# Will this change to a Trainium2 kernel pass its check?

The kernel runs 3 model parts in a row (bitnet, griffin, tinyllama) on the 8 cores of one Trainium2 chip. It is written with Tile and Bass and kept as a source tree under src/, which a build step joins into one file. The check builds it, runs it in the instruction-level simulator with the race detector on, and compares the outputs with a reference. The source before the change passes.

## The change

~~~diff
--- a/src/griffin/gates.py
+++ b/src/griffin/gates.py
@@ -23,32 +23,28 @@
         nc.scalar.activation(t["keep"], t["tr"], AF.Exp, scale=c, bias=c)
         nc.vector.scalar_tensor_tensor(t["minus"], t["keep"], -1.0, t["keep"], op0=OP.mult, op1=OP.mult)
         nc.vector.tensor_scalar(t["left"], t["minus"], 1.0, FLOOR, op0=OP.add, op1=OP.max)
-    def root(self):
-        self.k.nc.scalar.activation(self.t["root"], self.t["left"], AF.Sqrt)
-    def feed(self, psi, u):
+    def gate(self, psi, u):
         nc, t, i = self.k.nc, self.t, self.i
-        nc.vector.scalar_tensor_tensor(t["g1"], t["root"], 0.5, u, op0=OP.mult, op1=OP.mult)
         nc.scalar.activation(t["ti"], psi, AF.Tanh, scale=0.5, bias=self.half[:, 2 + i : 3 + i])
-        nc.vector.scalar_tensor_tensor(t["feed"], t["ti"], 1.0, t["g1"], op0=OP.add, op1=OP.mult)
+        nc.vector.scalar_tensor_tensor(t["g1"], t["ti"], 1.0, u, op0=OP.add, op1=OP.mult)
     def trail(self, out):
-        self.k.nc.vector.tensor_tensor_scan(out, self.t["keep"], self.t["feed"], 0.0, op0=OP.mult, op1=OP.add)
+        nc, t = self.k.nc, self.t
+        nc.scalar.activation(t["root"], t["left"], AF.Sqrt)
+        nc.vector.scalar_tensor_tensor(t["feed"], t["g1"], 0.5, t["root"], op0=OP.mult, op1=OP.mult)
+        nc.vector.tensor_tensor_scan(out, t["keep"], t["feed"], 0.0, op0=OP.mult, op1=OP.add)
 def recurrence(k, ex, gathered, chunks, wr, wi, u, side, prepared):
     (first, rest), mine = chunk_sources(chunks), k.tile("g_z_mine")
-    outputs = [Output(k.arena.bank("ri")[:, 0:T], w, c) for w in (wr, wi) for c in OWN_COLUMNS]
-    gates = [Gates(k, i, prepared) for i in range(2)]
-    for out in outputs[:2]:
+    outputs = [[Output(k.arena.bank("ri")[:, 0:T], w, c) for w in (wr, wi)] for c in OWN_COLUMNS]
+    for out in outputs[0]:
         out.add(k, first, False)
-    for n in range(2):
-        outputs[n].add(k, rest, True)
-        gates[n].keep(outputs[n].view)
-    for gate in gates:
-        gate.root()
-    load_table(k, 1, AF.Gelu_apprx_tanh)
-    for i in range(2):
-        outputs[2 + i].add(k, first + rest, True)
-        gates[i].feed(outputs[2 + i].view, u[i])
-        trail = k.tile(f"g_trail{i}")
-        gates[i].trail(trail[:])
+    for i, (keep, gate) in enumerate(outputs):
+        gates, trail = Gates(k, i, prepared), k.tile(f"g_trail{i}")
+        keep.add(k, first + rest if i else rest, True)
+        gates.keep(keep.view)
+        gate.add(k, first + rest if i else rest, True)
+        gates.gate(gate.view, u[i])
+        gates.trail(trail[:])
+        load_table(k, 1 + i, AF.Gelu_apprx_tanh if i else AF.Exp)
         k.nc.vector.tensor_tensor(mine[:, i, :], trail[:], side[i][:], op=OP.mult)
         ex.gather(gathered[i][:], mine[:, i, :])
 
--- a/src/griffin/layer.py
+++ b/src/griffin/layer.py
@@ -10,8 +10,7 @@
     w, x = k.stream, [y0[:, i, :] for i in range(2)]
     u, z = ([k.tile(f"g_{n}{i}") for i in range(2)] for n in "uz")
     keep_warm(k, 2.5)
-    for tiles, engine in ((range(10), "dve"), (range(10, 16), "act")):
-        branches.gain_weights(k, w["g_wu"], tiles, engine)
+    branches.gain_weights(k, w["g_wu"], range(8, 16), "dve")
     branches.gain_weights(k, w["g_wy"], range(8), "act")
     with exchange(k, u) as ex:
         rstd = Rstd(k, "g_n1", handover.rows, D)
--- a/src/griffin/plan.py
+++ b/src/griffin/plan.py
@@ -14,7 +14,7 @@
     *weight_plan("g_wd", 32, OWN, 2, 5, 10),
     ("g_rate", [P, 2], F32, 3, 7),
     ("g_half_b", [P, 4], F32, 3, 7),
-    *[(f"g_table{i}", [P, 1], F32, 6, 9) for i in range(2)],
+    *[(f"g_table{i}", [P, 1], F32, 6, 9) for i in range(3)],
     *[(f"g_sq{i}", [P, T], BF, 5, 6) for i in TWO],
     *[(f"g_x{i}", [P, 8, 1, T], BF, 5, 8) for i in TWO],
     ("g_row", [1, T], F32, 5, 6),
--- a/src/windows.py
+++ b/src/windows.py
@@ -1,13 +1,13 @@
 START, AFTER_MIX, IN_UP, IN_DOWN, IN_BRANCHES, IN_GATES, IN_OUT, IN_UP2, IN_PROJECT = range(9)
 WINDOWS = [
     ["b_wk", "b_wv", "b_wq", "b_wo"],
-    ["b_wg:4"],
-    ["b_wg:1", "b_wu", "b_wd"],
-    ["g_wu", "g_wy:1"],
-    ["g_wy:1", "g_wr"],
-    ["g_wi", "g_wo", "g_wg:2"],
-    ["g_wg:2"],
-    ["g_wup", "g_wd"],
+    ["b_wg"],
+    ["b_wu", "g_wu:1", "b_wd"],
+    ["g_wu:1", "g_wy:1"],
+    ["g_wy:1", "g_wr", "g_wi:1"],
+    ["g_wi:1", "g_wg:3", "g_wo"],
+    ["g_wg:1", "g_wup:1"],
+    ["g_wup:3", "g_wd"],
     ["t_wk", "t_wv", "t_wq", "t_kp_raw", "t_vp_raw", "t_wo", "b_ws"],
 ]
 LANDED = range(IN_UP, len(WINDOWS))
~~~

## Review

The change reorders the recurrence gates, alters the weight windows, the gain tiles of g_wu and the table tiles. This listing is to show which files the source tree holds.

~~~text
$ wc -l src/*
    1 src/NAME
   39 src/banks.py
   28 src/bitnet/angles.py
   58 src/bitnet/attend.py
   22 src/bitnet/config.py
   64 src/bitnet/embed.py
   76 src/bitnet/ffn.py
  104 src/bitnet/layer.py
   79 src/bitnet/plan.py
   33 src/bitnet/qkv.py
   30 src/bitnet/result.py
   30 src/bitnet/shared.py
   56 src/bitnet/weights.py
   37 src/bitnet/wo.py
  206 src/build.py
   43 src/common/arena.py
   14 src/common/base.py
   30 src/common/consts.py
   58 src/common/exchange.py
   19 src/common/gated.py
   19 src/common/handover.py
   26 src/common/kernel.py
   24 src/common/linear.py
   55 src/common/norms.py
    9 src/common/outputs.py
   12 src/common/rope.py
   30 src/common/section.py
    6 src/common/softmax.py
   71 src/common/stream.py
   16 src/common/transpose.py
   43 src/common/vectors.py
   11 src/common/warm.py
   54 src/griffin/branches.py
   15 src/griffin/config.py
   57 src/griffin/ffn.py
   53 src/griffin/gates.py
   43 src/griffin/layer.py
   46 src/griffin/plan.py
   17 src/griffin/result.py
   11 src/griffin/weights.py
   22 src/inputs.py
    5 src/main.py
   54 src/schedule.py
   15 src/tinyllama/angles.py
   80 src/tinyllama/attend.py
   25 src/tinyllama/cache.py
   13 src/tinyllama/config.py
   13 src/tinyllama/layer.py
   38 src/tinyllama/plan.py
   46 src/tinyllama/qkv.py
   17 src/tinyllama/weights.py
   27 src/tinyllama/wo.py
   13 src/windows.py
 2013 total
~~~

The listing shows 53 paths with src/griffin/gates.py at 53 lines. This read is to show the whole of gates.py: what do the gates read and write, and through which outputs?

~~~text
$ cat -n src/griffin/gates.py | sed -n '1,53p'
1	from src.common.base import AF, OP
2	from src.common.linear import Output
3	from src.griffin.config import OWN_COLUMNS, T, chunk_sources
4	FLOOR = 2.0**-100
5	def prepare(k):
6	    nc = k.nc
7	    rate, half = k.tile("g_rate"), k.tile("g_half_b")
8	    nc.scalar.activation(rate[:], k.vectors.both("griffin_rate"), AF.Softplus)
9	    nc.vector.tensor_scalar(rate[:], rate[:], -4.0, None, op0=OP.mult)
10	    for n, name in enumerate(("griffin_b_r", "griffin_b_i")):
11	        nc.vector.tensor_scalar(half[:, 2 * n : 2 * n + 2], k.vectors.both(name), 0.5, None, op0=OP.mult)
12	    return rate, half
13	def load_table(k, n, func):
14	    out = k.tile(f"g_table{n}")
15	    k.nc.scalar.activation(out[:], k.consts.ones32[:, 0:1], func)
16	class Gates:
17	    def __init__(self, k, i, prepared):
18	        self.k, self.i, (self.rate, self.half) = k, i, prepared
19	        self.t = {n: k.tile(f"g_{n}{i}")[:] for n in ("tr", "ti", "keep", "minus", "left", "root", "g1", "feed")}
20	    def keep(self, psr):
21	        nc, t, c, i = self.k.nc, self.t, self.rate[:, self.i : self.i + 1], self.i
22	        nc.scalar.activation(t["tr"], psr, AF.Tanh, scale=0.5, bias=self.half[:, i : i + 1])
23	        nc.scalar.activation(t["keep"], t["tr"], AF.Exp, scale=c, bias=c)
24	        nc.vector.scalar_tensor_tensor(t["minus"], t["keep"], -1.0, t["keep"], op0=OP.mult, op1=OP.mult)
25	        nc.vector.tensor_scalar(t["left"], t["minus"], 1.0, FLOOR, op0=OP.add, op1=OP.max)
26	    def root(self):
27	        self.k.nc.scalar.activation(self.t["root"], self.t["left"], AF.Sqrt)
28	    def feed(self, psi, u):
29	        nc, t, i = self.k.nc, self.t, self.i
30	        nc.vector.scalar_tensor_tensor(t["g1"], t["root"], 0.5, u, op0=OP.mult, op1=OP.mult)
31	        nc.scalar.activation(t["ti"], psi, AF.Tanh, scale=0.5, bias=self.half[:, 2 + i : 3 + i])
32	        nc.vector.scalar_tensor_tensor(t["feed"], t["ti"], 1.0, t["g1"], op0=OP.add, op1=OP.mult)
33	    def trail(self, out):
34	        self.k.nc.vector.tensor_tensor_scan(out, self.t["keep"], self.t["feed"], 0.0, op0=OP.mult, op1=OP.add)
35	def recurrence(k, ex, gathered, chunks, wr, wi, u, side, prepared):
36	    (first, rest), mine = chunk_sources(chunks), k.tile("g_z_mine")
37	    outputs = [Output(k.arena.bank("ri")[:, 0:T], w, c) for w in (wr, wi) for c in OWN_COLUMNS]
38	    gates = [Gates(k, i, prepared) for i in range(2)]
39	    for out in outputs[:2]:
40	        out.add(k, first, False)
41	    for n in range(2):
42	        outputs[n].add(k, rest, True)
43	        gates[n].keep(outputs[n].view)
44	    for gate in gates:
45	        gate.root()
46	    load_table(k, 1, AF.Gelu_apprx_tanh)
47	    for i in range(2):
48	        outputs[2 + i].add(k, first + rest, True)
49	        gates[i].feed(outputs[2 + i].view, u[i])
50	        trail = k.tile(f"g_trail{i}")
51	        gates[i].trail(trail[:])
52	        k.nc.vector.tensor_tensor(mine[:, i, :], trail[:], side[i][:], op=OP.mult)
53	        ex.gather(gathered[i][:], mine[:, i, :])
~~~

The listing shows src/griffin/plan.py at 46 lines. This read is to show which lifetimes and shapes the gate tiles, g_wu and the tables have in the plan.

~~~text
$ cat -n src/griffin/plan.py | sed -n '1,46p'
1	from src.common.base import BF, F32, P
2	from src.common.norms import rstd_plan
3	from src.common.stream import weight_plan
4	from src.griffin.config import OWN, OWN_HIDDEN, T
5	TWO, FOUR = range(2), range(4)
6	PLAN = [
7	    *weight_plan("g_wu", 16, OWN, 2, 2, 6),
8	    *weight_plan("g_wy", 16, OWN, 2, 2, 6),
9	    *weight_plan("g_wr", 16, OWN, 2, 3, 7),
10	    *weight_plan("g_wi", 16, OWN, 2, 3, 7),
11	    *weight_plan("g_wo", 16, OWN, 2, 3, 8),
12	    *weight_plan("g_wg", 16, OWN_HIDDEN, 4, 4, 9),
13	    *weight_plan("g_wup", 16, OWN_HIDDEN, 4, 5, 9),
14	    *weight_plan("g_wd", 32, OWN, 2, 5, 10),
15	    ("g_rate", [P, 2], F32, 3, 7),
16	    ("g_half_b", [P, 4], F32, 3, 7),
17	    *[(f"g_table{i}", [P, 1], F32, 6, 9) for i in range(2)],
18	    *[(f"g_sq{i}", [P, T], BF, 5, 6) for i in TWO],
19	    *[(f"g_x{i}", [P, 8, 1, T], BF, 5, 8) for i in TWO],
20	    ("g_row", [1, T], F32, 5, 6),
21	    ("g_rows", [8, T], F32, 5, 6),
22	    *rstd_plan("g_n1", T, 6, 6),
23	    *[(f"g_side_in{i}", [P, T], F32, 6, 6) for i in TWO],
24	    *[(f"g_side{i}", [P, T], F32, 6, 7) for i in TWO],
25	    ("g_bias", [P, 2], F32, 3, 6),
26	    *[(f"g_wide{i}", [P, T + 3], F32, 3, 6) for i in TWO],
27	    *[(f"g_conv{i}_{j}", [P, T], F32, 6, 7) for i in TWO for j in FOUR],
28	    ("g_u_mine", [P, 2, T], BF, 6, 7),
29	    *[(f"g_u{i}", [P, 8, 1, T], BF, 6, 7) for i in TWO],
30	    *[(f"g_{n}{i}", [P, T], F32, 7, 7) for i in TWO for n in ("tr", "ti", "keep", "minus", "left", "root", "g1", "feed", "trail")],
31	    ("g_z_mine", [P, 2, T], BF, 6, 8),
32	    *[(f"g_z{i}", [P, 8, 1, T], BF, 6, 8) for i in TWO],
33	    *[(f"g_x1_{i}", [P, T], F32, 8, 10) for i in TWO],
34	    *[(f"g_x1_mine{i}", [P, T], BF, 8, 9) for i in TWO],
35	    *[(f"g_sq1_{i}", [P, T], BF, 8, 8) for i in TWO],
36	    *[(f"g_x1g{i}", [P, 8, 1, T], BF, 8, 9) for i in TWO],
37	    ("g_row1", [1, T], F32, 8, 9),
38	    ("g_rows1", [8, T], F32, 8, 9),
39	    *rstd_plan("g_n2", T, 9, 9),
40	    *[(f"g_h_{n}{i}", [P, T], F32, 9, 9) for n in "abc" for i in FOUR],
41	    *[(f"g_hid_mine{i}", [P, T], BF, 9, 10) for i in FOUR],
42	    *[(f"g_hid{i}", [P, 8, 1, T], BF, 9, 10) for i in FOUR],
43	    ("g_y", [P, 2, T], BF, 10, 12),
44	    ("g_y_mine", [P, 2, OWN], BF, 11, 12),
45	    ("g_y_all", [P, 8, 2, OWN], BF, 11, 13),
46	]
~~~

The listing shows src/common/stream.py at 71 lines. This read is to show how WINDOWS entries with a suffix such as :1 or :4 become weight loads, and what waits guard them.

~~~text
$ cat -n src/common/stream.py | sed -n '1,71p'
1	from src.common.base import BF, P
2	from src.common.exchange import reads_gathered
3	RING = 24
4	def weight_plan(name, tiles, columns, parts, born, dies):
5	    return [(f"{name}_{i}", [P, n, columns], BF, born, dies) for i, (_, n) in enumerate(cut(tiles, parts))]
6	def landed_plan(windows):
7	    return [(f"landed{n}", [1, 8], BF, 0, 99) for n in windows]
8	def cut(tiles, parts):
9	    step = -(-tiles // parts)
10	    return [(first, min(step, tiles - first)) for first in range(0, tiles, step)]
11	class Weight:
12	    def __init__(self, tiles, step):
13	        self.tiles, self.step = tiles, step
14	    def __call__(self, tile, columns=slice(None)):
15	        return self.tiles[tile // self.step][:, tile % self.step, columns]
16	class Stream:
17	    def __init__(self, k, loads, windows):
18	        self.k, self.done, self.count = k, {}, 0
19	        self.sems = [k.tc.alloc_semaphore(f"stream{i}") for i in range(RING)]
20	        self.loads, self.windows = dict(loads), windows
21	        assert set(self.loads) == {n.partition(":")[0] for w in windows for n in w}
22	    def issue(self, tile, pairs, reads=(), queue=None):
23	        k, sem = self.k, self.sems[self.count % RING]
24	        self.count += 1
25	        with k.tc.tile_critical(name=f"load{self.count}", done={(sem, 16 * len(pairs)): [t[:] for t in (tile, *reads)]}):
26	            for out, in_ in pairs:
27	                (queue or k.nc.sync).dma_start(out=out, in_=in_).then_inc(sem, 16)
28	    def load(self, item):
29	        name, _, count = item.partition(":")
30	        makers = self.loads[name](self.k)
31	        weight = self.done.setdefault(name, Weight([], 0))
32	        first = len(weight.tiles)
33	        for i in range(first, first + int(count) if count else len(makers)):
34	            tile = self.k.tile(f"{name}_{i}")
35	            self.issue(tile, makers[i](tile))
36	            weight.tiles.append(tile)
37	            weight.step = weight.tiles[0].shape[1]
38	    def window(self, n, after=None, sent=None):
39	        if sent is not None:
40	            tile = self.k.arena.made[sent]
41	            at = (slice(0, 1), *[0] * (len(tile.shape) - 2), slice(0, 8))
42	            source = self.k.zeros if tile.dtype == BF else self.k.consts.ones32
43	            self.k.nc.sync.dma_start(out=tile[at], in_=source[0:1, 0:8])
44	        if after is not None:
45	            tile = self.k.tile(f"landed{n}")
46	            reads_gathered(self.k, self.k.nc.sync.dma_start(out=tile[:], in_=after[0:1, 0:8]))
47	        for item in self.windows[n]:
48	            self.load(item)
49	    def __getitem__(self, name: str):
50	        return self.done[name]
51	def by_rows(pieces, parts, pattern="(k p) c -> p k c", **sizes):
52	    views = [(at, v.rearrange(pattern, **(sizes or dict(p=P))), v.shape[1]) for at, v in pieces]
53	    def part(first, n):
54	        return lambda tile: [(tile[:, :, at : at + width], v[:, first : first + n, :]) for at, v, width in views]
55	    return [part(first, n) for first, n in cut(views[0][1].shape[1], parts)]
56	def sliced(weight, parts):
57	    return lambda k: by_rows([(0, k.ins[weight][:, :])], parts)
58	def grouped(weight, group, parts, run=None):
59	    def load_short(k):
60	        view = k.ins[weight].rearrange("(r p i) c -> i p r c", p=P, i=group)
61	        def part(first, n):
62	            at = [(i, slice(c, c + run)) for i in range(group) for c in range(0, view.shape[3], run)]
63	            return lambda tile: [(tile[:, i::group, c], view[i, :, first : first + n, c]) for i, c in at]
64	        return [part(first, n) for first, n in cut(view.shape[2], parts)]
65	    def load(k):
66	        view = k.ins[weight].rearrange("(r p i) c -> p r (i c)", p=P, i=group)
67	        ranks = view.shape[1]
68	        def part(first, n):
69	            return lambda tile: [(tile[:].rearrange("p (r i) c -> p r (i c)", i=group), view[:, first : first + n])]
70	        return [part(first, n) for first, n in cut(ranks, parts)]
71	    return load_short if run else load
~~~

The listing shows src/griffin/layer.py at 43 lines. This read is to show the order of branches, gates and gain weights in the griffin layer.

~~~text
$ cat -n src/griffin/layer.py | sed -n '1,43p'
1	from src.common.base import AF
2	from src.common.exchange import exchange
3	from src.common.handover import HandOver
4	from src.common.norms import Rstd
5	from src.common.warm import keep_warm
6	from src.griffin import branches, ffn, gates
7	from src.griffin.config import D
8	from src.windows import IN_GATES, IN_OUT, IN_PROJECT, IN_UP2
9	def run(k, y0, handover, rates, conv, last_output, send_next):
10	    w, x = k.stream, [y0[:, i, :] for i in range(2)]
11	    u, z = ([k.tile(f"g_{n}{i}") for i in range(2)] for n in "uz")
12	    keep_warm(k, 2.5)
13	    for tiles, engine in ((range(10), "dve"), (range(10, 16), "act")):
14	        branches.gain_weights(k, w["g_wu"], tiles, engine)
15	    branches.gain_weights(k, w["g_wy"], range(8), "act")
16	    with exchange(k, u) as ex:
17	        rstd = Rstd(k, "g_n1", handover.rows, D)
18	        own_u, side = branches.branches(k, ex, u, handover.chunks, rstd, w["g_wu"], w["g_wy"], conv)
19	    w.window(IN_GATES, u[0][:, 0, 0, :])
20	    gates.load_table(k, 0, AF.Exp)
21	    with exchange(k, [*z, last_output.tails]) as ex:
22	        last_output.send(ex)
23	        last_output.turn(0)
24	        gates.recurrence(k, ex, z, u, w["g_wr"], w["g_wi"], own_u, side, rates)
25	    w.window(IN_OUT, z[0][:, 0, 0, :])
26	    last_output.turn(1)
27	    keep_warm(k, 2.0)
28	    handover = HandOver(k, ("g_sq1_", "g_x1g", "g_row1", "g_rows1"), 2)
29	    with exchange(k, handover.outs) as ex:
30	        x1 = ffn.output_projection(k, ex, handover, z, w["g_wo"], x)
31	    w.window(IN_UP2, handover.chunks[0][:, 0, 0, :])
32	    hidden = [k.tile(f"g_hid{i}") for i in range(4)]
33	    keep_warm(k, 3.0)
34	    with exchange(k, hidden) as ex:
35	        started = ffn.start_up(k, handover.chunks, Rstd(k, "g_n2", handover.rows, D), w["g_wg"], w["g_wup"])
36	        ffn.finish_up(k, ex, hidden, handover.chunks, started, w["g_wup"])
37	    w.window(IN_PROJECT, hidden[2][:, 0, 0, :])
38	    gathered = k.tile("t_x")
39	    keep_warm(k, 3.0)
40	    with exchange(k, [gathered]) as ex:
41	        y = ffn.down(k, hidden, w["g_wd"], x1)
42	        send_next(ex, gathered, y)
43	    return y, gathered
~~~

The listing shows src/griffin/branches.py at 54 lines. This read is to show what gain_weights does to the tiles it is given and which tiles the change leaves out.

~~~text
$ cat -n src/griffin/branches.py | sed -n '1,54p'
1	from src.common.base import AF, OP, P
2	from src.common.linear import Output
3	from src.griffin.config import OWN_COLUMNS, T, chunk_sources
4	def prepare(k):
5	    v, bias, total = k.nc.vector, k.vectors.both("griffin_b_u"), k.tile("g_bias")
6	    wide = [k.tile(f"g_wide{i}") for i in range(2)]
7	    v.tensor_tensor(total[:], k.vectors.both("griffin_taps0"), k.vectors.both("griffin_taps1"), op=OP.add)
8	    for j in (2, 3):
9	        v.tensor_tensor(total[:], total[:], k.vectors.both(f"griffin_taps{j}"), op=OP.add)
10	    v.tensor_tensor(total[:], total[:], bias, op=OP.mult)
11	    for i in range(2):
12	        v.tensor_scalar(wide[i][:, 0:3], k.vectors("griffin_b_u", i).to_broadcast([P, 3]), -1.0, None, op0=OP.mult)
13	    return total, wide
14	def gain_weights(k, weights, tiles, engine):
15	    for tile in tiles:
16	        view, gain = weights(tile), k.vectors(f"griffin_g_a{tile // 2}", tile % 2)
17	        if engine == "act":
18	            k.nc.scalar.activation(view, view, AF.Copy, scale=gain)
19	        else:
20	            k.nc.vector.tensor_scalar(view, view, gain, None, op0=OP.mult)
21	def convolve(k, i, wide, total, mine):
22	    v, acc = k.nc.vector, [k.tile(f"g_conv{i}_{j}") for j in range(4)]
23	    tap = lambda j: k.vectors(f"griffin_taps{j}", i)
24	    v.tensor_scalar(acc[0][:], wide[:, 0:T], tap(0), total[:, i : i + 1], op0=OP.mult, op1=OP.add)
25	    for j in (1, 2):
26	        v.scalar_tensor_tensor(acc[j][:], wide[:, j : j + T], tap(j), acc[j - 1][:], op0=OP.mult, op1=OP.add)
27	    def last(out):
28	        v.scalar_tensor_tensor(out, wide[:, 3 : 3 + T], tap(3), acc[2][:], op0=OP.mult, op1=OP.add)
29	        return out
30	    last(mine)
31	    return lambda: last(acc[3][:])
32	def branches(k, ex, gathered, chunks, rstd, wu, wy, prepared):
33	    nc, (first, rest) = k.nc, chunk_sources(chunks)
34	    outputs = [Output(k.arena.bank("uy")[:, 0:T], w, OWN_COLUMNS[i]) for w in (wu, wy) for i in range(2)]
35	    total, wide = prepared
36	    for out in outputs[:2]:
37	        out.add(k, first, False)
38	    outputs[0].add(k, rest, True)
39	    rstd.totals()
40	    outputs[1].add(k, rest, True)
41	    r, own, side, mine = rstd.spread(), [], [], k.tile("g_u_mine")
42	    for i in range(2):
43	        nc.vector.tensor_tensor(wide[i][:, 3 : 3 + T], outputs[i].view, r[:], op=OP.mult)
44	        own.append(convolve(k, i, wide[i], total, mine[:, i, :]))
45	        ex.gather(gathered[i][:], mine[:, i, :])
46	    own = [make() for make in own]
47	    gain_weights(k, wy, range(8, 16), "act")
48	    for i in range(2):
49	        outputs[2 + i].add(k, first + rest, True)
50	        a = k.tile(f"g_side_in{i}")
51	        nc.vector.tensor_tensor(a[:], outputs[2 + i].view, r[:], op=OP.mult)
52	        side.append(k.tile(f"g_side{i}"))
53	        nc.scalar.activation(side[i][:], a[:], AF.Gelu_apprx_tanh, bias=k.vectors("griffin_b_y", i))
54	    return own, side
~~~

The five files and the diff show gain_weights on g_wu cut from tiles 0 to 15 down to tiles 8 to 15. Hazards: unscaled g_wu tiles 0 to 7, the "ri" and "uy" bank rotation, arena placement, stream counts. Where else are gains applied?

~~~text
$ grep -rnE 'gain_weights|griffin_g_a|g_wu|gain' src
src/griffin/layer.py:14:        branches.gain_weights(k, w["g_wu"], tiles, engine)
src/griffin/layer.py:15:    branches.gain_weights(k, w["g_wy"], range(8), "act")
src/griffin/layer.py:18:        own_u, side = branches.branches(k, ex, u, handover.chunks, rstd, w["g_wu"], w["g_wy"], conv)
src/griffin/layer.py:35:        started = ffn.start_up(k, handover.chunks, Rstd(k, "g_n2", handover.rows, D), w["g_wg"], w["g_wup"])
src/griffin/layer.py:36:        ffn.finish_up(k, ex, hidden, handover.chunks, started, w["g_wup"])
src/griffin/plan.py:7:    *weight_plan("g_wu", 16, OWN, 2, 2, 6),
src/griffin/plan.py:13:    *weight_plan("g_wup", 16, OWN_HIDDEN, 4, 5, 9),
src/griffin/weights.py:3:    ("g_wu", grouped("griffin_w_u", 2, 2)),
src/griffin/weights.py:9:    ("g_wup", grouped("griffin_w_mup", 2, 4)),
src/griffin/branches.py:14:def gain_weights(k, weights, tiles, engine):
src/griffin/branches.py:16:        view, gain = weights(tile), k.vectors(f"griffin_g_a{tile // 2}", tile % 2)
src/griffin/branches.py:18:            k.nc.scalar.activation(view, view, AF.Copy, scale=gain)
src/griffin/branches.py:20:            k.nc.vector.tensor_scalar(view, view, gain, None, op0=OP.mult)
src/griffin/branches.py:47:    gain_weights(k, wy, range(8, 16), "act")
src/windows.py:6:    ["g_wu", "g_wy:1"],
src/windows.py:10:    ["g_wup", "g_wd"],
src/inputs.py:19:    sources.append(([f"griffin_g_a{r}" for r in range(8)], ins["griffin_g_a"].rearrange("(r c) -> r c", r=8)))
src/inputs.py:20:    gain = lambda cut: row_of(ins["bitnet_g_m"][cut])
src/inputs.py:21:    cut = [("bitnet_g_m", lambda: gain(k.rank.own(256))), ("bitnet_g_m3", lambda: gain(k.rank.shared(128, 2048)))]
src/bitnet/layer.py:14:    x, gain = embed.load_input(k)
src/bitnet/layer.py:25:    return x, gain, table, mask
src/bitnet/layer.py:26:def turned_input(k, x, gain):
src/bitnet/layer.py:30:    hT = embed.turn_input(k, x, gain)
src/bitnet/layer.py:92:    x, gain, table, mask = load(k, after_input)
src/bitnet/layer.py:95:    hT, rstd = turned_input(k, x, gain)
src/bitnet/plan.py:19:    ("b_gain_bf", [P, TILES], BF, 0, 0),
src/bitnet/plan.py:20:    ("b_gain", [P, TILES], F32, 0, 0),
src/bitnet/embed.py:11:    gain = k.tile("b_gain_bf")
src/bitnet/embed.py:12:    k.nc.scalar.dma_start(out=gain[:], in_=k.ins["bitnet_g_a"].rearrange("(p k) -> p k", k=TILES))
src/bitnet/embed.py:13:    return tiles, gain
src/bitnet/embed.py:23:def turn_input(k, tiles, gain_bf):
src/bitnet/embed.py:25:    out, gain = k.tile("b_hT"), k.tile("b_gain")
src/bitnet/embed.py:26:    nc.vector.tensor_copy(gain[:], gain_bf[:])
src/bitnet/embed.py:36:                    evacuate(k, out[:, j, :], bank[:, j % 3, :], gain[:, j : j + 1], engine=("dve", "act")[b % 2])
src/bitnet/wo.py:26:        gain = k.vectors("bitnet_g_m3") if i == 2 else k.vectors("bitnet_g_m", i)
src/bitnet/wo.py:27:        k.nc.vector.tensor_scalar(send[:], x1[i][:], gain, None, op0=OP.mult)
~~~

The grep shows gain_weights called for g_wu at layer.py line 14 and for g_wy at layer.py line 15 and branches.py line 47, so the change leaves g_wu tiles 0 to 7 unscaled. The open hazard of memory placement depends on how tiles get addresses from the plan. This read is to show how arena.py places tiles and banks.

~~~text
$ cat -n src/common/arena.py | sed -n '1,43p'
1	from src.common.base import BF, F32, P, size_of
2	LIMIT = 207 * 1024
3	BANK_BYTES = 2048
4	class Entry:
5	    def __init__(self, name, shape, dtype, born, dies):
6	        self.name, self.shape, self.dtype, self.born, self.dies = name, list(shape), dtype, born, dies
7	        size = size_of(dtype)
8	        for n in shape[1:]:
9	            size *= n
10	        self.size = -(-size // 32) * 32
11	        self.offset = None
12	def place(entries: list[Entry], limit: int = LIMIT) -> int:
13	    top, done = 0, []
14	    for e in sorted(entries, key=lambda e: (-e.size, e.born, e.name)):
15	        spot = 0
16	        for other in sorted((o for o in done if o.born <= e.dies and e.born <= o.dies), key=lambda o: o.offset):
17	            if other.offset - spot >= e.size:
18	                break
19	            spot = max(spot, other.offset + other.size)
20	        e.offset = spot
21	        done.append(e)
22	        top = max(top, spot + e.size)
23	    assert top <= limit, f"SBUF plan needs {top} bytes a partition, {limit} are there"
24	    return top
25	class Arena:
26	    def __init__(self, sbuf, psum, entries: list[tuple], banks: dict[str, tuple]):
27	        self.sbuf, self.psum, self.banks, self.uses, self.made = sbuf, psum, banks, {}, {}
28	        self.entries = {e[0]: Entry(*e) for e in entries}
29	        assert len(self.entries) == len(entries), "two entries of one name"
30	        self.top = place(list(self.entries.values()))
31	    def tile(self, name: str):
32	        e = self.entries.pop(name)
33	        self.made[name] = tile = self.sbuf.tile(e.shape, e.dtype, name=name, tag=name, offset=e.offset)
34	        return tile
35	    def bank(self, name: str, dtype=F32):
36	        n = self.uses[name] = self.uses.get(name, -1) + 1
37	        bank = self.banks[name][n % len(self.banks[name])]
38	        shape = [P, BANK_BYTES // size_of(dtype)]
39	        return self.psum.tile(shape, dtype, name=f"{name}_{n}", tag=f"{name}_{bank}", offset=bank * BANK_BYTES)
40	    def half(self, name: str):
41	        return self.bank(name, BF)
42	def usage(entries) -> list[int]:
43	    return [sum(e.size for e in entries if e.born <= s <= e.dies) for s in range(14)]
~~~

place in arena.py uses born and dies. The open hazard of bank rotation depends on the bank table. This read is to show which PSUM banks the names ri and uy map to, and how many each rotates through.

~~~text
$ cat -n src/banks.py | sed -n '1,39p'
1	BANKS = {
2	    "turn": (0, 1, 2, 3, 4, 5, 6),
3	    "kv": (7, 0, 1),
4	    "vt": (2, 3),
5	    "spread": (4,),
6	    "angle": (5, 6),
7	    "q": (3, 0, 7),
8	    "s": (4, 5, 6, 4, 5, 6, 0, 1),
9	    "pT": (2, 3, 4),
10	    "mix": (1, 7, 5),
11	    "own": (4, 5),
12	    "vec": (5,),
13	    "wo": (7, 0, 6),
14	    "down": (3, 4, 5),
15	    "sq": (1, 2),
16	    "tot": (1,),
17	    "rest": (2,),
18	    "gu": (3, 4, 5, 6, 7, 0),
19	    "y": (2, 3, 4),
20	    "uy": (5, 6, 7, 0),
21	    "ri": (1, 2, 3, 4),
22	    "go": (5, 6),
23	    "gd": (7, 0),
24	    "kT": (2, 3, 4),
25	    "tx": (5,),
26	    "tq": (6,),
27	    "tk": (7,),
28	    "tv": (0,),
29	    "trs": (1,),
30	    "qT": (5,),
31	    "ts": (2, 3, 4, 6),
32	    "tp": (7, 0),
33	    "tm": (1,),
34	    "two": (5,),
35	    "shared": (6,),
36	    "y2": (2,),
37	    "tangle": (2,),
38	    "warm": (3, 0, 0, 0, 2, 3),
39	}
~~~

The missing gain turns on the reference. This search is to show where reference.py holds the griffin gain and its input distribution.

~~~text
$ grep -rnE 'griffin_g_a|g_a' reference.py
19:    return {'bitnet_x': _draw(ks[0], (320, 2560), 1.0, 0.0), 'bitnet_g_a': _draw(ks[1], (2560,), 0.1, 1.0), 'bitnet_w_q': _draw(ks[2], (2560, 2560), 0.025694, 0.0), 'bitnet_w_k': _draw(ks[3], (2560, 640), 0.025694, 0.0), 'bitnet_w_v': _draw(ks[4], (2560, 640), 0.019764, 0.0), 'bitnet_w_o': _draw(ks[5], (2560, 2560),
34:def _bitnet(x, g_a, w_q, w_k, w_v, w_o, g_m, w_gate, w_up, w_down, cos, sin):
35:    x, g_a, w_q, w_k, w_v, w_o, g_m, w_gate, w_up, w_down, cos, sin = (a.astype(jnp.float32) for a in (x, g_a, w_q, w_k, w_v, w_o, g_m, w_gate, w_up, w_down, cos, sin))
36:    h = _rms(x, g_a, 1e-06)
54:def _griffin(x, g_a, w_y, b_y, w_u, b_u, taps, rate, w_r, b_r, w_i, b_i, w_o, b_o, g_m, w_mgate, w_mup, w_mdown):
55:    x, g_a, w_y, b_y, w_u, b_u, taps, rate, w_r, b_r, w_i, b_i, w_o, b_o, g_m, w_mgate, w_mup, w_mdown = (a.astype(jnp.float32) for a in (x, g_a, w_y, b_y, w_u, b_u, taps, rate, w_r, b_r, w_i, b_i, w_o, b_o, g_m, w_mgate, w_mup, w_mdown))
56:    h = _rms(x, g_a, 1e-06)
75:def _tinyllama(x, g_a, w_q, w_k, w_v, k_past, v_past, w_o, cos, sin):
76:    x, g_a, w_q, w_k, w_v, k_past, v_past, w_o, cos, sin = (a.astype(jnp.float32) for a in (x, g_a, w_q, w_k, w_v, k_past, v_past, w_o, cos, sin))
77:    h = _rms(x, g_a, 1e-06)
91:def reference(bitnet_x, bitnet_g_a, bitnet_w_q, bitnet_w_k, bitnet_w_v, bitnet_w_o, bitnet_g_m, bitnet_w_gate, bitnet_w_up, bitnet_w_down, bitnet_cos, bitnet_sin, griffin_g_a, griffin_w_y, griffin_b_y, griffin_w_u, griffin_b_u, griffin_taps, griffin_rate, griffin_w_r, griffin_b_r, griffin_w_i, griffin_b_i, griffin_w
92:    y0 = _bitnet(bitnet_x, bitnet_g_a, bitnet_w_q, bitnet_w_k, bitnet_w_v, bitnet_w_o, bitnet_g_m, bitnet_w_gate, bitnet_w_up, bitnet_w_down, bitnet_cos, bitnet_sin)
93:    y1 = _griffin(y0[:256, :2048], griffin_g_a, griffin_w_y, griffin_b_y, griffin_w_u, griffin_b_u, griffin_taps, griffin_rate, griffin_w_r, griffin_b_r, griffin_w_i, griffin_b_i, griffin_w_o, griffin_b_o, griffin_g_m, griffin_w_mgate, griffin_w_mup, griffin_w_mdown)
94:    y2 = _tinyllama(y1[208:, :2048], tinyllama_g_a, tinyllama_w_q, tinyllama_w_k, tinyllama_w_v, tinyllama_k_past, tinyllama_v_past, tinyllama_w_o, tinyllama_cos, tinyllama_sin)
~~~

The grep pointed to reference.py lines 19, 36 and 56: griffin applies g_a inside _rms. This read is to show the draw of griffin_g_a, and how u enters y1.

~~~text
$ cat -n reference.py | sed -n '1,75p'
1	"""3 layers in a row; each one after the first takes a block of the output before it, and every output is returned.
2	1. One Llama-style squared-ReLU 2B (BitNet b1.58 shapes, bf16 weights) layer on a 320-token prompt.
3	2. RecurrentGemma-style recurrent block on 256 positions.
4	3. One TinyLlama-1.1B layer, one new token for each of 48 sequences with a cache of 640: the attention half.
5	"""
6	import jax
7	import jax.numpy as jnp
8	kernel_name = 'stack_bitnet_griffin_tinyllama'
9	
10	def _draw(key, shape, scale, shift):
11	    return (shift + scale * jax.random.normal(key, shape, jnp.float32)).astype(jnp.bfloat16)
12	
13	def _angles(first, count, width, base):
14	    steps = base ** (-jnp.arange(0, width, 2, dtype=jnp.float32) / width)
15	    return jnp.arange(first, first + count, dtype=jnp.float32)[:, None] * steps[None, :]
16	
17	def setup_inputs():
18	    ks = jax.random.split(jax.random.key(0), 39)
19	    return {'bitnet_x': _draw(ks[0], (320, 2560), 1.0, 0.0), 'bitnet_g_a': _draw(ks[1], (2560,), 0.1, 1.0), 'bitnet_w_q': _draw(ks[2], (2560, 2560), 0.025694, 0.0), 'bitnet_w_k': _draw(ks[3], (2560, 640), 0.025694, 0.0), 'bitnet_w_v': _draw(ks[4], (2560, 640), 0.019764, 0.0), 'bitnet_w_o': _draw(ks[5], (2560, 2560), 0.039528, 0.0), 'bitnet_g_m': _draw(ks[6], (2560,), 0.1, 1.0), 'bitnet_w_gate': _draw(ks[7], (2560, 3456), 0.019764, 0.0), 'bitnet_w_up': _draw(ks[8], (2560, 3456), 0.019764, 0.0), 'bitnet_w_down': _draw(ks[9], (3456, 2560), 0.01701, 0.0), 'bitnet_cos': jnp.cos(_angles(0, 320, 128, 500000.0)).astype(jnp.bfloat16), 'bitnet_sin': jnp.sin(_angles(0, 320, 128, 500000.0)).astype(jnp.bfloat16), 'griffin_g_a': _draw(ks[12], (2048,), 0.1, 1.0), 'griffin_w_y': _draw(ks[13], (2048, 2048), 0.022097, 0.0), 'griffin_b_y': _draw(ks[14], (2048,), 0.1, 0.0), 'griffin_w_u': _draw(ks[15], (
20	
21	def _rms(v, gain, eps):
22	    return v * jax.lax.rsqrt(jnp.mean(v * v, axis=-1, keepdims=True) + eps) * gain
23	
24	def _turn_bitnet(v, cos, sin):
25	    n = cos.shape[-1]
26	    lo, hi, rest = (v[..., :n].copy(), v[..., n:2 * n].copy(), v[..., 2 * n:].copy())
27	    return jnp.concatenate([lo * cos - hi * sin, hi * cos + lo * sin, rest], axis=-1)
28	
29	def _turn_tinyllama(v, cos, sin):
30	    n = cos.shape[-1]
31	    lo, hi, rest = (v[..., :n].copy(), v[..., n:2 * n].copy(), v[..., 2 * n:].copy())
32	    return jnp.concatenate([lo * cos - hi * sin, hi * cos + lo * sin, rest], axis=-1)
33	
34	def _bitnet(x, g_a, w_q, w_k, w_v, w_o, g_m, w_gate, w_up, w_down, cos, sin):
35	    x, g_a, w_q, w_k, w_v, w_o, g_m, w_gate, w_up, w_down, cos, sin = (a.astype(jnp.float32) for a in (x, g_a, w_q, w_k, w_v, w_o, g_m, w_gate, w_up, w_down, cos, sin))
36	    h = _rms(x, g_a, 1e-06)
37	    q = (h @ w_q).reshape(320, 5, 4, 128)
38	    k = (h @ w_k).reshape(320, 5, 128)
39	    val = (h @ w_v).reshape(320, 5, 128)
40	    q = _turn_bitnet(q, cos[:, None, None, :], sin[:, None, None, :])
41	    k = _turn_bitnet(k, cos[:, None, :], sin[:, None, :])
42	    s = jnp.einsum('tkge,rke->kgtr', q, k) * 0.088388348
43	    gap = jnp.arange(320)[:, None] - jnp.arange(320)[None, :]
44	    s = jnp.where(gap >= 0, s, -jnp.inf)
45	    mix = jnp.einsum('kgtr,rke->tkge', jax.nn.softmax(s, axis=-1), val).reshape(320, 2560)
46	    y = mix @ w_o
47	    x = x + y
48	    h = _rms(x, g_m, 1e-06)
49	    hid = jnp.square(jnp.maximum(h @ w_gate, 0.0)) * (h @ w_up)
50	    y = hid @ w_down
51	    x = x + y
52	    return x.astype(jnp.bfloat16)
53	
54	def _griffin(x, g_a, w_y, b_y, w_u, b_u, taps, rate, w_r, b_r, w_i, b_i, w_o, b_o, g_m, w_mgate, w_mup, w_mdown):
55	    x, g_a, w_y, b_y, w_u, b_u, taps, rate, w_r, b_r, w_i, b_i, w_o, b_o, g_m, w_mgate, w_mup, w_mdown = (a.astype(jnp.float32) for a in (x, g_a, w_y, b_y, w_u, b_u, taps, rate, w_r, b_r, w_i, b_i, w_o, b_o, g_m, w_mgate, w_mup, w_mdown))
56	    h = _rms(x, g_a, 1e-06)
57	    side = jax.nn.gelu(h @ w_y + b_y, approximate=True)
58	    u = h @ w_u + b_u
59	    wide = jnp.pad(u, ((3, 0), (0, 0)))
60	    u = sum((wide[j:j + 256, :] * taps[j] for j in range(4)))
61	    keep = jnp.exp(-8.0 * jax.nn.sigmoid(u @ w_r + b_r) * jax.nn.softplus(rate))
62	    feed = jnp.sqrt(1.0 - keep * keep) * jax.nn.sigmoid(u @ w_i + b_i) * u
63	
64	    def step(state, now):
65	        state = now[0] * state + now[1]
66	        return (state, state)
67	    _, trail = jax.lax.scan(step, jnp.zeros_like(u[0]), (keep, feed))
68	    x = x + trail * side @ w_o + b_o
69	    h = _rms(x, g_m, 1e-06)
70	    hid = jax.nn.gelu(h @ w_mgate, approximate=True) * (h @ w_mup)
71	    y = hid @ w_mdown
72	    x = x + y
73	    return x.astype(jnp.bfloat16)
74	
75	def _tinyllama(x, g_a, w_q, w_k, w_v, k_past, v_past, w_o, cos, sin):
~~~

reference.py lines 56 to 58 multiply h by g_a ahead of w_u, with a spread of 0.1 around 1.0. This search is to show the order of the load lists in griffin/weights.py and their part counts against the new windows.

~~~text
$ grep -rnE 'grouped\(|sliced\(' src/griffin/weights.py
3:    ("g_wu", grouped("griffin_w_u", 2, 2)),
4:    ("g_wy", grouped("griffin_w_y", 2, 2)),
5:    ("g_wr", grouped("griffin_w_r", 2, 2)),
6:    ("g_wi", grouped("griffin_w_i", 2, 2)),
7:    ("g_wo", grouped("griffin_w_o", 2, 2)),
8:    ("g_wg", grouped("griffin_w_mgate", 2, 4)),
9:    ("g_wup", grouped("griffin_w_mup", 2, 4)),
10:    ("g_wd", grouped("griffin_w_mdown", 4, 2, 256)),
~~~

The weights file shows two parts for g_wu, g_wy, g_wr, g_wi, g_wo and four for g_wg and g_wup, so the window counts add up. No tolerance number was shown; that stays open.

## Verdict

1. The change splits and moves weight loads, reorders the recurrence per half, adds g_table2, and gains g_wu tiles 8 to 15 only.
2. Windows: griffin/weights.py lines 3 to 9 give two parts for g_wu and g_wi, four for g_wg and g_wup, and the new counts sum to these.
3. Banks: "ri" holds banks 1 to 4 and the change still takes four outputs, so each has its own bank.
4. Recurrence: (ti + 1) * u * 0.5 * root equals the old feed. Gate tiles are separate per half, phase 7. g_table2 adds 32 bytes; the placement total was not computed.
5. Gain: before, layer.py lines 13 to 14 scaled g_wu tiles 0 to 15. The grep over src shows gain_weights called only at layer.py lines 14 and 15 and branches.py line 47; the last two treat g_wy. Tiles 0 to 7 now enter the matmul unscaled, while reference.py lines 56 and 58 apply g_a to every column, drawn around 1.0 with spread 0.1.
6. This weighs most: half of the inputs of u lack their gain, so u and y1 deviate. The tolerance was not seen and stays open; wrong values is likeliest.

Forecast: wrong values.

## The check

~~~text
tile_stack_bitnet_griffin_tinyllama.py: 51 modules, 1854 lines
Relative error of output 0 in the simulator: 5.014e-03
Relative error of output 1 in the simulator: 3.155e-02
Relative error of output 2 in the simulator: 3.254e-02
E   AssertionError: relative error 3.155239e-02 > 2e-2 in output 1
E   assert 0.03155238789250208 < 0.02
1 failed
~~~

## Finding the cause

The check printed relative error 3.155239e-02 above 2e-2 in output 1, while output 0 is at 5.014e-03. This read is to show what src/bitnet/ffn.py runs on the engines in rest_weights and up.

~~~text
$ cat -n src/bitnet/ffn.py | sed -n '1,76p'
1	from src.bitnet.config import OWN_HIDDEN, REST, REST_AT, REST_ROWS, T, hidden_chunks, model_chunks
2	from src.bitnet.wo import COLUMNS
3	from src.common.base import AF, OP, P
4	from src.common.gated import Job, run
5	from src.common.linear import Output
6	from src.common.stream import Weight
7	MAIN = 256
8	def rest_weights(k, wg, wu):
9	    tiles = [k.tile(f"b_wr_{i}") for i in range(5)]
10	    for tile, gate, lift in zip(tiles, wg.tiles, wu.tiles):
11	        k.nc.gpsimd.memset(tile[:, :, REST:REST_AT], 0.0)
12	        for at, source in ((0, gate), (REST_AT, lift)):
13	            k.nc.gpsimd.tensor_copy(tile[:, :, at : at + REST], source[:, :, OWN_HIDDEN - REST :])
14	    return Weight(tiles, 4)
15	def clear_rests(k, gathered):
16	    k.nc.vector.memset(gathered[3][32:REST_AT], 0.0)
17	def activate(r3):
18	    def steps(s, job, ready):
19	        nc, (a, b, c), n = s.k.nc, job.scratch, job.result.shape[0]
20	        if n == P:
21	            relu = s.signal(nc.scalar.activation(a[:], job.gate, AF.Relu), "act")
22	            s.wait(nc.scalar, relu)
23	            s.wait(nc.vector, s.signal(nc.scalar.activation(b[:], a[:], AF.Square), "act"))
24	            scaled = s.signal(nc.vector.tensor_tensor(c[:], b[:], r3[:], op=OP.mult), "dve")
25	            lift = job.lift
26	        else:
27	            s.wait(nc.scalar, *ready)
28	            copied = s.signal(nc.scalar.copy(a[:n], job.lift), "act")
29	            s.wait(nc.vector, *ready)
30	            once = s.signal(nc.vector.scalar_tensor_tensor(b[:n], job.gate, 0.0, r3[:n], op0=OP.max, op1=OP.mult), "dve")
31	            s.wait(nc.vector, once)
32	            scaled = s.signal(nc.vector.scalar_tensor_tensor(c[:n], job.gate, 0.0, b[:n], op0=OP.max, op1=OP.mult), "dve")
33	            lift, ready = a[:n], [copied]
34	        s.wait(nc.vector, *ready, scaled)
35	        return s.signal(nc.vector.tensor_tensor(job.result, lift, c[:n], op=OP.mult), "dve")
36	    return steps
37	def up(k, ex, gathered, chunks, rstd, wg, wu, wr):
38	    sources = model_chunks(chunks)
39	    every = [s for chunk in sources for s in chunk]
40	    banks = [k.arena.bank("gu") for _ in range(6)]
41	    gates, lifts = ([Output(banks[at + i][:, 0:T], w, slice(i, 3 * P, 3)) for i in range(3)] for at, w in ((0, wg), (3, wu)))
42	    for n, chunk in enumerate(sources):
43	        for gate in gates:
44	            gate.add(k, chunk, n == 2)
45	    rstd.totals()
46	    lifts[0].add(k, every[:16], False)
47	    r3 = rstd.spread()
48	    lifts[0].add(k, every[16:], True)
49	    mine = [k.tile(f"b_hid_mine{i}") for i in range(4)]
50	    scratch = [[k.tile(f"b_h_{n}{i}") for n in "abc"] for i in range(4)]
51	    jobs = [
52	        Job(gates[i].view, lifts[i], every if i else None, scratch[i], mine[i][:], mine[i], [banks[i], banks[3 + i]])
53	        for i in range(3)
54	    ]
55	    bank = k.arena.bank("rest")
56	    last = Output(bank[:REST_ROWS, 0:T], wr, slice(0, REST_ROWS))
57	    rest, lift = mine[3][:REST], last.view[REST_AT:REST_ROWS]
58	    jobs.append(Job(last.view[0:REST], last, every, scratch[3], rest, mine[3], [bank], lift))
59	    run(k, "b_up", jobs, activate(r3), [*wu.tiles, *wr.tiles, *chunks, r3])
60	    for out, source in zip(gathered[:3], mine):
61	        ex.gather(out[:], source[:])
62	    ex.gather_all([(gathered[3][0:REST, 1:9, :], rest), (gathered[3][REST_AT:REST_ROWS, 0:8, :], rest)])
63	def down(k, chunks, weights, x1, done):
64	    main, tail = k.tile("b_y_main_mine"), k.tile("b_y_tail_mine")
65	    outputs = [Output(k.arena.bank("down")[:, 0:T], weights, c) for c in COLUMNS[:2]]
66	    sources = hidden_chunks(chunks)
67	    for n in range(3):
68	        for out in outputs:
69	            out.add(k, sources[n], False)
70	    for i, out in enumerate(outputs):
71	        out.add(k, sources[3], True)
72	        k.nc.vector.tensor_tensor(main[:, i, :], out.view[:, 0:MAIN], x1[i][:, 0:MAIN], op=OP.add)
73	        done(i, main)
74	    for i, out in enumerate(outputs):
75	        k.nc.vector.tensor_tensor(tail[:, i, :], out.view[:, MAIN:], x1[i][:, MAIN:], op=OP.add)
76	    return main, tail
~~~

The run failed on output 1, the griffin layer. This search is to show whether check.log names any race, deadlock or warning beside the relative errors.

~~~text
$ grep -rnE 'Race|deadlock|warn|Warn|conflict|rror|assert' check.log
28:E   AssertionError: relative error 3.155239e-02 > 2e-2 in output 1
29:E   assert 0.03155238789250208 < 0.02
~~~

This read is to show the changed src/griffin/layer.py at lines 9 to 20, and which lines scale g_wu now.

~~~text
$ cat -n src/griffin/layer.py | sed -n '8,26p'
8	from src.windows import IN_GATES, IN_OUT, IN_PROJECT, IN_UP2
9	def run(k, y0, handover, rates, conv, last_output, send_next):
10	    w, x = k.stream, [y0[:, i, :] for i in range(2)]
11	    u, z = ([k.tile(f"g_{n}{i}") for i in range(2)] for n in "uz")
12	    keep_warm(k, 2.5)
13	    branches.gain_weights(k, w["g_wu"], range(8, 16), "dve")
14	    branches.gain_weights(k, w["g_wy"], range(8), "act")
15	    with exchange(k, u) as ex:
16	        rstd = Rstd(k, "g_n1", handover.rows, D)
17	        own_u, side = branches.branches(k, ex, u, handover.chunks, rstd, w["g_wu"], w["g_wy"], conv)
18	    w.window(IN_GATES, u[0][:, 0, 0, :])
19	    gates.load_table(k, 0, AF.Exp)
20	    with exchange(k, [*z, last_output.tails]) as ex:
21	        last_output.send(ex)
22	        last_output.turn(0)
23	        gates.recurrence(k, ex, z, u, w["g_wr"], w["g_wi"], own_u, side, rates)
24	    w.window(IN_OUT, z[0][:, 0, 0, :])
25	    last_output.turn(1)
26	    keep_warm(k, 2.0)
~~~

A place for the missing scaling is the function before_up in src/schedule.py, which calls gates.prepare and branches.prepare. This search is to show its lines in the changed source, and every call of gain_weights there is now.

~~~text
$ grep -rnE 'gain_weights|before_up|meanwhile|def rest_weights' src
src/griffin/layer.py:13:    branches.gain_weights(k, w["g_wu"], range(8, 16), "dve")
src/griffin/layer.py:14:    branches.gain_weights(k, w["g_wy"], range(8), "act")
src/griffin/branches.py:14:def gain_weights(k, weights, tiles, engine):
src/griffin/branches.py:47:    gain_weights(k, wy, range(8, 16), "act")
src/schedule.py:30:    def before_up():
src/schedule.py:33:    y0, tail, handover, shared = bitnet.run(k, after_input, before_up)
src/tinyllama/qkv.py:38:def queries_key_value(k, x, weights, angles, meanwhile):
src/tinyllama/qkv.py:44:    ps, done = project(k, x, weights["t_wq"], "tq"), meanwhile()
src/bitnet/layer.py:68:def feed_forward(k, x1, handover, meanwhile):
src/bitnet/layer.py:71:    meanwhile()
src/bitnet/layer.py:91:def run(k, after_input, meanwhile):
src/bitnet/layer.py:104:    return feed_forward(k, x1, handover, meanwhile)
src/bitnet/ffn.py:8:def rest_weights(k, wg, wu):
~~~

Layer.py line 13 now scales g_wu tiles 8 to 15, and the grep of gain_weights over src lists no call for tiles 0 to 7; the search of check.log lists no race or deadlock line. Does scaling tiles 0 to 7 in before_up bring output 1 under 2e-2?

The check names relative error 3.155239e-02 above 2e-2 in output 1, the griffin layer, while output 0 stands at 5.014e-03. The change replaced the loop over range(10) and range(10, 16) in src/griffin/layer.py by one call at line 13 for range(8, 16). The other calls of gain_weights, at layer.py line 14 and branches.py line 47, treat g_wy. So g_wu tiles 0 to 7 reach the matmuls of branches unscaled, and half of the inputs of u lose griffin_g_a, which reference.py line 56 applies. The change lets g_wu_0 land in window IN_UP, before meanwhile at bitnet/layer.py line 71 calls before_up, likely so that these tiles could be scaled there; that call is missing.

~~~diff
--- a/src/schedule.py
+++ b/src/schedule.py
@@ -30,6 +30,7 @@
     def before_up():
         made["rates"], made["conv"] = gates.prepare(k), branches.prepare(k)
         made["angles"] = angles.spread(k, made["angles"])
+        branches.gain_weights(k, k.stream["g_wu"], range(8), "dve")
     y0, tail, handover, shared = bitnet.run(k, after_input, before_up)
     output0, all1, all_shared = out0.Output(k, tail, handover.chunks), k.tile("g_y_all"), k.tile("b_y_shared")
     blocks = cache.query_blocks(k)
~~~

The kernel likely builds and runs without a race, because g_wu_0 is loaded in IN_UP and the vectors are turned before it. Output 1 and output 2 likely return below 2e-2, and output 0 stays near 5.0e-03.

~~~text
tile_stack_bitnet_griffin_tinyllama.py: 51 modules, 1855 lines
Relative error of output 0 in the simulator: 5.014e-03
Relative error of output 1 in the simulator: 6.483e-03
Relative error of output 2 in the simulator: 6.536e-03
1 passed
~~~

## Why

The change left src/griffin/layer.py with one gain_weights call for g_wu, over tiles 8 to 15, where the source before scaled tiles 0 to 15 in a loop of two calls. No other call in src/ scaled g_wu, so tiles 0 to 7 reached the matmuls of src/griffin/branches.py without griffin_g_a, which reference.py applies ahead of w_u. The changed kernel failed with relative error 3.155e-02 in output 1, above 2e-2. Adding only the call for range(8) in before_up of src/schedule.py brought output 1 to 6.483e-03 and output 2 from 3.254e-02 to 6.536e-03, so the runs isolate the missing gain. The kernel failed with eight of the sixteen g_wu tiles unscaled, and held where gain_weights covered all sixteen ahead of the matmuls.

Read before the verdict: src/griffin/gates.py:1-53, src/griffin/plan.py:1-46, src/common/stream.py:1-71, src/griffin/layer.py:1-43, src/griffin/branches.py:1-54, src/common/arena.py:1-43, src/banks.py:1-39, reference.py:1-75.
